# Will this change to a Trainium2 kernel pass its check?

The kernel runs 3 model parts in a row (gptneo, difft, gpt2xl) on the 8 cores of one Trainium2 chip. It is written with Tile and Bass and kept as a source tree under src/, which a build step joins into one file. The check builds it, runs it in the instruction-level simulator with the race detector on, and compares the outputs with a reference. The source before the change passes.

## The change

~~~diff
--- a/src/common/exchange.py
+++ b/src/common/exchange.py
@@ -29,8 +29,6 @@
         self._send(piece, send, rearrange="R p S f -> S p R f")
     def gather(self, piece, send):
         self._send(piece, send, repeat="R p f -> S p R f")
-    def gather_rows(self, piece, send):
-        self._send(piece, send, repeat="R p f -> S R p f")
     def wait(self, engine, piece):
         if piece in self.arrived:
             (sem, count), tile = self.arrived.pop(piece), self.tiles[piece][:]
--- a/src/common/output.py
+++ b/src/common/output.py
@@ -1,18 +1,33 @@
+from src.common import rank0
 from src.common.evac import evac
 from src.common.transpose import turn
 from src.common.types import BF16
-def own_tokens(ctx, which, y, width, tiles, own, rows):
-    nc, n, k = ctx.nc, len(tiles) * own, width // 128
-    recv = nc.dram_tensor(f"rows_{which}_{tiles[0]}", [8, n, width], BF16)
-    exchange = ctx.mesh.open(f"rows_{which}_{tiles[0]}", [recv])
-    for d in range(0, k, 4):
-        bank = turn(ctx, [y[:, d + j, :] for j in range(4)], 128, n)
-        evac(ctx, rows[:, d * 128 : (d + 4) * 128].rearrange("p (b r) -> p b r", b=4), bank)
-        yield True
-    exchange.gather_rows(0, rows[:])
-    yield True
-    exchange.wait(nc.sync, 0)
-    out = ctx.outs[which]
-    for j, g in enumerate(tiles):
-        nc.sync.dma_start(out=out[g * 128 : (g + 1) * 128, :].rearrange("(r i) d -> r i d", r=8), in_=recv[:, j * own : (j + 1) * own, :])
+class Output:
+    def __init__(self, ctx, which, name, n, width):
+        self.ctx, self.which, self.name, self.n, self.width = ctx, which, name, n, width
+        self.rows = ctx.arena.new(name, [n, width], BF16)
+        self.recv = ctx.nc.dram_tensor("recv_" + name.replace(".", "_"), [8, n, width], BF16)
+    def turn(self, y, count):
+        for d in range(0, count // 128, 4):
+            blocks = range(d, min(d + 4, count // 128))
+            bank = turn(self.ctx, [y[:, k, :] for k in blocks], 128, self.n)
+            evac(self.ctx, self.rows[:, d * 128 : (d + len(blocks)) * 128].rearrange("p (b r) -> p b r", r=128), bank)
+            yield True
+        rest = count % 128
+        if rest:
+            evac(self.ctx, self.rows[:, count - rest : count], turn(self.ctx, [y[0:rest, count // 128, :]], rest, self.n)[:, 0, :])
+            yield True
+    def store(self, pieces):
+        for own, cores, out in pieces:
+            self.ctx.nc.sync.dma_start(out=out, in_=self.recv[0:cores, own, :])
+def send(ctx, name, outputs):
+    return rank0.send(ctx.mesh, name, [(o.recv, o.rows[:]) for o in outputs])
+def store(ctx, name, outputs, arrival, pieces):
+    with ctx.tc.If(ctx.pid == 0):
+        for o in outputs:
+            ctx.mesh.await_(ctx.nc.sync, f"{name}_{o.which}_{o.n}", *arrival, o.recv[:, :, :])
+        for o, p in zip(outputs, pieces):
+            o.store(p)
+def token_tiles(ctx, which, tiles, own):
+    return [(slice(j * own, (j + 1) * own), 8, ctx.outs[which][g * 128 : (g + 1) * 128, :].rearrange("(r i) d -> r i d", r=8)) for j, g in enumerate(tiles)]
 
--- /dev/null
+++ b/src/common/rank0.py
@@ -0,0 +1,29 @@
+from functools import cache
+from concourse.libnrt import ArmIdentity, PhysicalAddress, get_dma_mask_from_physical, logical_to_physical_core_id
+from src.common.types import CORES
+CORE_IDS = 512
+NODE = 128
+def route(arm):
+    rank = arm.logical % CORES
+    target = logical_to_physical_core_id(arm.logical - rank, arm.node_id_4)
+    return rank, PhysicalAddress.from_phys(target, node_id=arm.node_id_4), get_dma_mask_from_physical(int(arm) % NODE, target)
+@cache
+def arrivals():
+    totals = {}
+    for k in range(NODE):
+        arm = ArmIdentity(k, n=NODE)
+        totals[arm.logical // CORES] = totals.get(arm.logical // CORES, 0) + route(arm)[2].bit_count()
+    assert len(set(totals.values())) == 1, totals
+    return totals[0]
+def send(mesh, name, blocks):
+    nc = mesh.ctx.nc
+    arrived = mesh.ctx.tc.alloc_semaphore(f"rank0_{name}", fresh=True)
+    local = mesh.ctx.tc.alloc_semaphore(f"rank0_sent_{name}")
+    tensors = [t for recv, rows in blocks for t in (recv[:, :, :], rows)]
+    with mesh.section(f"rank0_{name}", tensors):
+        for arm in nc.gpsimd.switch_core_id(n=CORE_IDS):
+            rank, target, engines = route(arm)
+            for recv, rows in blocks:
+                nc.gpsimd.remote_dma(recv[rank, :, :], rows, arrived, local, pid=target.pnc, routing_id=target.rid, dma_engine_mask=engines)
+    return arrived, arrivals() * len(blocks)
+
--- a/src/difft/finish.py
+++ b/src/difft/finish.py
@@ -1,11 +1,8 @@
-from src.common import output
 from src.common.types import BF16
-from src.difft.config import CHUNKS, D, KD, OWN, slots
+from src.difft.config import KD, slots
 def finish(ctx, c):
     a, n = ctx.arena, slots(c)
     y = a.new(f"d.y.{c}", [128, KD, n], BF16)
     yield from ctx.ex[f"d.d.{c}"].sums(y)
     ctx.nc.vector.tensor_add(out=y[:], in0=y[:], in1=a[f"d.x1.{c}"][:])
-def out(ctx, c):
-    yield from output.own_tokens(ctx, 1, ctx.arena[f"d.y.{c}"], D, CHUNKS[c], OWN, ctx.arena.new(f"d.nat.{c}", [slots(c), D], BF16))
 
--- a/src/difft/qkv.py
+++ b/src/difft/qkv.py
@@ -8,8 +8,8 @@
     view = bank.rearrange("p (h two a) -> p h two a", h=4, two=2)
     cos = trig[:, 0, g, :].unsqueeze(1).unsqueeze(1).broadcast_to([128, 4, 2, 48])
     sin = trig[:, 1, g, :].unsqueeze(1).broadcast_to([128, 4, 48])
-    by_cos = ctx.work.tile([128, 4, 2, 48], F32, name="by_cos", tag="by_cos", bufs=1)
-    by_sin = ctx.work.tile([128, 4, 2, 48], F32, name="by_sin", tag="by_sin", bufs=1)
+    by_cos = ctx.sums.tile([128, 4, 2, 48], F32, name="by_cos", tag="centred")
+    by_sin = ctx.sums.tile([128, 4, 2, 48], F32, name="by_sin", tag="scaled")
     out = ctx.work.tile([128, 4, 2, 48], BF16, name="turned", tag="turned")
     nc.vector.tensor_tensor(out=by_cos[:], in0=view, in1=cos, op=ALU.mult)
     nc.vector.tensor_tensor(out=by_sin[:, :, 0, :], in0=view[:, :, 1, :], in1=sin, op=ALU.mult)
--- a/src/gpt2xl/config.py
+++ b/src/gpt2xl/config.py
@@ -7,17 +7,17 @@
 OWN, OWNERS = 8, 6
 SLOTS = KD * OWN
 BUFFERS = {
-    "x.wqkv": (KD * 3 * QKV * 2, "d.ab", "x.a"),
-    "x.wo": (2 * D * 2, "d.ab", "x.a"),
+    "x.wqkv": (KD * 3 * QKV * 2, "d.qb", "x.a"),
+    "x.wo": (2 * D * 2, "d.qb", "x.a"),
     "x.wup": (KD * HID * 2, "d.ub", "x.f"),
     "x.wdn": (KF * D * 2, "d.ub", "x.f"),
     "x.cols": (91 * 4, "g.qa", "end"),
     "x.cols.rows": (256, "load", "g.qa"),
     "x.mask": (4, "load", "x.a"),
-    "x.raw": (RAW * STAGE * 512, "g.ob", "g.ob"),
-    "x.kT": (2 * B * PITCH * 2, "g.ob", "x.a"),
-    "x.v": (B * 256 * 2, "d.ab", "x.a"),
-    "x.qz": (6 * ZPITCH * 2, "d.ab", "x.a"),
+    "x.raw": (RAW * STAGE * 512, "g.ob", "g.fa"),
+    "x.kT": (2 * B * PITCH * 2, "g.fa", "x.a"),
+    "x.v": (B * 256 * 2, "d.fa", "x.a"),
+    "x.qz": (6 * ZPITCH * 2, "d.fa", "x.a"),
     "x.x3": (SLOTS * 2, "d.qb", "x.a"),
     "x.hs": (SLOTS * 2, "d.qb", "x.a"),
     "x.h": (8 * SLOTS * 2, "d.qb", "x.a"),
@@ -37,7 +37,6 @@
     "x.rd": (8 * SLOTS * 2, "d.db", "end"),
     "x.y": (SLOTS * 2, "end", "end"),
     "x.rows": (D * 2, "end", "end"),
-    "x.all": (8 * D * 2, "end", "end"),
 }
 EXCHANGES = {
     "x.h0": ("tokens", "x.hs", "x.h", KD, OWN, 1),
--- a/src/gpt2xl/ffn.py
+++ b/src/gpt2xl/ffn.py
@@ -1,9 +1,7 @@
-from src.common.evac import evac
 from src.common.matmul import weights_still
 from src.common.norm import blocks
-from src.common.transpose import turn
 from src.common.types import ACTF, BF16
-from src.gpt2xl.config import B, D, HID, KD, KF, OWN, OWNERS
+from src.gpt2xl.config import B, D, HID, KD, KF, OWN
 from src.gpt2xl.oproj import partial
 from src.gpt2xl.qkv import sequences
 def up(ctx):
@@ -18,17 +16,7 @@
     w, hid, rows = ctx.xw["dn"], ctx.arena["x.hid"], dict(blocks(HID))
     yield from partial(ctx, "x.d", range(KF), lambda k, d, n: w(k)[:, d * 128 : d * 128 + n], lambda k: hid[0 : rows[k], k, :])
 def finish(ctx):
-    a, nc, n = ctx.arena, ctx.nc, OWN
-    y, rows, every = a.new("x.y", [128, KD, n], BF16), a.new("x.rows", [n, D], BF16), a.new("x.all", [n, 8, D], BF16)
-    exchange = ctx.mesh.open("x.all", [every])
+    y = ctx.arena.new("x.y", [128, KD, OWN], BF16)
     yield from ctx.ex["x.d"].sums(y)
-    nc.vector.tensor_add(out=y[:], in0=y[:], in1=a["x.x1"][:])
-    for d0, d1 in ((0, 8), (8, 12)):
-        evac(ctx, rows[:, d0 * 128 : d1 * 128].rearrange("p (b r) -> p b r", r=128), turn(ctx, [y[:, d, :] for d in range(d0, d1)], 128, n))
-    evac(ctx, rows[:, 1536:1600], turn(ctx, [y[0:64, 12, :]], 64, n)[:, 0, :])
-    yield True
-    exchange.gather(0, rows[:])
-    yield True
-    exchange.wait(nc.sync, 0)
-    nc.sync.dma_start(out=ctx.outs[2].rearrange("(r j) d -> j r d", j=n), in_=every[:, 0:OWNERS, :])
+    ctx.nc.vector.tensor_add(out=y[:], in0=y[:], in1=ctx.arena["x.x1"][:])
 
--- a/src/gptneo/finish.py
+++ b/src/gptneo/finish.py
@@ -1,8 +1,7 @@
-from src.common import output
 from src.common.norm import norm
 from src.common.types import BF16
 from src.difft import config as difft
-from src.gptneo.config import CHUNKS, D, KD, OWN, slots
+from src.gptneo.config import KD, slots
 def sums(ctx, c):
     yield from ctx.ex[f"g.d.{c}"].sums(ctx.arena.new(f"g.y.{c}", [128, KD, slots(c)], BF16))
 def finish(ctx, c):
@@ -10,7 +9,4 @@
     first, m = difft.first_slot(c), difft.slots(c)
     nc.vector.tensor_add(out=y[:], in0=y[:], in1=a[f"g.x1.{c}"][:])
     yield from norm(ctx, ctx.ex[f"d.h0.{c}"], y[:, 0 : difft.KD, first : first + m], difft.D, m, difft.EPS, ctx.d("g_a"))
-def out(ctx, c):
-    a = ctx.arena
-    yield from output.own_tokens(ctx, 0, a[f"g.y.{c}"], D, CHUNKS[c], OWN, a.new(f"g.nat.{c}", [slots(c), D], BF16))
 
--- a/src/schedule.py
+++ b/src/schedule.py
@@ -1,9 +1,10 @@
-from src.common import consts
+from src.common import consts, output
 from src.common.order import chain, part, run, weave
+from src.common.output import Output, token_tiles
 from src.common.shared import open_exchange
-from src.difft import attn as d_attn, ffn as d_ffn, finish as d_finish, load as d_load, oproj as d_oproj, qkv as d_qkv
-from src.gpt2xl import attn as x_attn, ffn as x_ffn, load as x_load, oproj as x_oproj, qkv as x_qkv
-from src.gptneo import attn as g_attn, ffn as g_ffn, finish as g_finish, load as g_load, oproj as g_oproj, qkv as g_qkv
+from src.difft import attn as d_attn, config as d_config, ffn as d_ffn, finish as d_finish, load as d_load, oproj as d_oproj, qkv as d_qkv
+from src.gpt2xl import attn as x_attn, config as x_config, ffn as x_ffn, load as x_load, oproj as x_oproj, qkv as x_qkv
+from src.gptneo import attn as g_attn, config as g_config, ffn as g_ffn, finish as g_finish, load as g_load, oproj as g_oproj, qkv as g_qkv
 def start(c):
     g_load.rows(c)
     consts.make(c)
@@ -29,37 +30,51 @@
     weave(g_qkv.qkv(c, "b"), (chain(g_attn.attention(c, "a"), g_oproj.project(c, "a")), 1, 1))
 def g_ob(c):
     x_load.first_keys(c)
-    weave(g_attn.attention(c, "b"), (x_load.keys(c), 2, 0.7), (g_oproj.middle(c, "a"), 3, 1.5))
+    weave(g_attn.attention(c, "b"), (g_oproj.middle(c, "a"), 3, 1.5))
     run(g_oproj.project(c, "b"))
 def g_fa(c):
-    weave(chain(g_ffn.up(c, "a"), g_ffn.down(c, "a")), (g_oproj.middle(c, "b"), 6, 2.5), (g_finish.sums(c, "a"), 23, 4))
+    weave(chain(g_ffn.up(c, "a"), g_ffn.down(c, "a")), (x_load.keys(c), 1, 2.4), (g_oproj.middle(c, "b"), 7, 2.5), (g_finish.sums(c, "a"), 25, 4))
 def g_ub(c):
     d_load.weights1(c)
-    weave(g_ffn.up(c, "b"), (g_finish.finish(c, "a"), 4, 1), (d_qkv.qkv(c, "a"), 11, 1.5))
+    weave(g_ffn.up(c, "b"), (g_finish.finish(c, "a"), 5, 1), (d_qkv.qkv(c, "a"), 11, 1.5))
 def g_db(c):
     d_load.weights2(c)
-    weave(g_ffn.down(c, "b"), (chain(d_attn.attention(c, "a"), d_oproj.project(c, "a")), 1, 1.2), (g_finish.sums(c, "b"), 7, 4), (d_oproj.middle(c, "a"), 14, 1))
+    weave(g_ffn.down(c, "b"), (chain(d_attn.attention(c, "a"), d_oproj.project(c, "a")), 1, 1.2), (g_finish.sums(c, "b"), 9, 4), (d_oproj.middle(c, "a"), 15, 1))
 def d_fa(c):
+    x_load.values(c)
     weave(chain(d_ffn.up(c, "a"), d_ffn.down(c, "a")), (g_finish.finish(c, "b"), 1, 3))
 def d_qb(c):
+    x_load.weights1(c)
     weave(d_qkv.qkv(c, "b"), (chain(d_finish.finish(c, "a"), x_qkv.first_norm(c)), 5, 1.5))
 def d_ab(c):
-    x_load.weights1(c)
-    x_load.values(c)
     weave(d_attn.attention(c, "b"), (x_qkv.qkv(c), 1, 0.6))
     run(d_oproj.project(c, "b"))
 def x_a(c):
     weave(chain(x_attn.attention(c), x_oproj.project(c)), (d_oproj.middle(c, "b"), 4, 3))
 def d_ub(c):
+    c.stream.gate(c.ex["d.h1.b"].exchange.arrived[1])
     x_load.weights2(c)
     x_load.weights3(c)
-    weave(d_ffn.up(c, "b"), (x_oproj.middle(c), 3, 2), (chain(g_finish.out(c, "a"), g_finish.out(c, "b"), d_finish.out(c, "a")), 2, 0.7))
+    c.out = [Output(c, 0, f"g.nat.{k}", g_config.slots(k), g_config.D) for k in "ab"] + [Output(c, 1, "d.nat.a", d_config.slots("a"), d_config.D)]
+    turns = [o.turn(c.arena[y], o.width) for o, y in zip(c.out, ("g.y.a", "g.y.b", "d.y.a"))]
+    weave(d_ffn.up(c, "b"), (x_oproj.middle(c), 3, 2), (chain(*turns), 2, 0.7))
+    c.out_sent = output.send(c, "first", c.out)
 def d_db(c):
     run(d_ffn.down(c, "b"))
+    tiles = [token_tiles(c, 0, g_config.CHUNKS[k], g_config.OWN) for k in "ab"] + [token_tiles(c, 1, d_config.CHUNKS["a"], d_config.OWN)]
+    output.store(c, "first", c.out, c.out_sent, tiles)
 def x_f(c):
     weave(chain(x_ffn.up(c), x_ffn.down(c)), (d_finish.finish(c, "b"), 8, 4))
 def end(c):
-    run(d_finish.out(c, "b"), x_ffn.finish(c))
+    y1, y2 = Output(c, 1, "d.nat.b", d_config.slots("b"), d_config.D), Output(c, 2, "x.rows", x_config.OWN, x_config.D)
+    run(y1.turn(c.arena["d.y.b"], y1.width))
+    sent = output.send(c, "second", [y1])
+    run(x_ffn.finish(c))
+    run(y2.turn(c.arena["x.y"], y2.width))
+    last = output.send(c, "third", [y2])
+    output.store(c, "second", [y1], sent, [token_tiles(c, 1, d_config.CHUNKS["b"], d_config.OWN)])
+    rows = c.outs[2].rearrange("(r j) d -> r j d", j=x_config.OWN)
+    output.store(c, "third", [y2], last, [[(slice(0, x_config.OWN), x_config.OWNERS, rows)]])
 PHASES = [
     ("load", ("g.h0.a", "g.h0.b"), lambda c: start(c)),
     ("g.qa", (), lambda c: g_qa(c)),
~~~

## Review

The change replaces the own_tokens output path with remote sends to core 0, moves several gpt2xl buffers to other phases and shares difft rotary scratch tiles. How does src/common/exchange.py define the mesh, its section method, await_ and the gather paths, and which semaphores do they use?

~~~text
$ cat -n src/common/exchange.py | sed -n '1,75p'
1	from contextlib import contextmanager
2	from src.common.types import GROUPS
3	RING = 8
4	IN_FLIGHT = 2
5	class Exchange:
6	    def __init__(self, mesh, name, tiles):
7	        self.mesh, self.name, self.tiles, self.waited, self.arrived = mesh, name, tiles, False, {}
8	        ctx = mesh.ctx
9	        self.ready = ctx.tc.alloc_semaphore(f"ready_{name}", fresh=True)
10	        with mesh.section(f"open_{name}", [t[:] for t in tiles]):
11	            signal = ctx.nc.gpsimd.remote_sem_update_broadcast(self.ready, mesh.signalled, release=[t[:] for t in tiles], bir_kernel_barrier=GROUPS if mesh.first else None)
12	        self.all_ready = signal.ins.remote_sem_inc()
13	        mesh.signals += signal.ins.local_sem_inc()
14	        mesh.first = False
15	    def _send(self, piece, send, **pattern):
16	        mesh, tile = self.mesh, self.tiles[piece]
17	        mesh.retire()
18	        arrived = mesh.ctx.tc.alloc_semaphore(f"got_{self.name}_{piece}", fresh=True)
19	        slot = mesh.slot()
20	        local = mesh.sent[slot]
21	        with mesh.section(f"send_{self.name}_{piece}", [tile[:], send]):
22	            if not self.waited:
23	                mesh.ctx.nc.gpsimd.wait_ge(self.ready, self.all_ready)
24	            go = mesh.ctx.nc.gpsimd.remote_dma_broadcast_einops(tile[:], send, arrived, local, **pattern)
25	        self.waited, self.arrived[piece] = True, (arrived, go.ins.remote_sem_inc())
26	        mesh.counts[slot] += go.ins.local_sem_inc()
27	        mesh.flying.append((mesh.phase, f"{self.name}_{piece}", slot, mesh.counts[slot], send))
28	    def scatter(self, piece, send):
29	        self._send(piece, send, rearrange="R p S f -> S p R f")
30	    def gather(self, piece, send):
31	        self._send(piece, send, repeat="R p f -> S p R f")
32	    def gather_rows(self, piece, send):
33	        self._send(piece, send, repeat="R p f -> S R p f")
34	    def wait(self, engine, piece):
35	        if piece in self.arrived:
36	            (sem, count), tile = self.arrived.pop(piece), self.tiles[piece][:]
37	            self.mesh.await_(engine, f"{self.name}_{piece}", sem, count, tile)
38	class Mesh:
39	    def __init__(self, ctx):
40	        self.ctx, self.first, self.count, self.phase, self.flying = ctx, True, 0, 0, []
41	        self.signals, self.signalled = 0, ctx.tc.alloc_semaphore("signalled")
42	        self.ring = [ctx.tc.alloc_semaphore(f"step_{i}") for i in range(RING)]
43	        self.sent, self.counts, self.sends = [ctx.tc.alloc_semaphore(f"sent_{i}") for i in range(RING)], [0] * RING, 0
44	    def _step(self):
45	        self.count += 1
46	        return self.ring[self.count % RING]
47	    def slot(self):
48	        self.sends += 1
49	        while any(f[2] == self.sends % RING for f in self.flying):
50	            self.retire(len(self.flying) - 1)
51	        return self.sends % RING
52	    @contextmanager
53	    def section(self, name, tensors):
54	        step = self._step()
55	        with self.ctx.tc.tile_critical(name=name, done={(step, 1): tensors}):
56	            yield
57	            self.ctx.nc.gpsimd.nop().then_inc(step, 1)
58	    def await_(self, engine, name, sem, count, tensor):
59	        step = self._step()
60	        with self.ctx.tc.tile_critical(name=f"wait_{name}", done={(step, 1): [tensor]}):
61	            engine.clobber_nop([engine.lower_ap(tensor)])
62	            engine.wait_ge(sem, count).then_inc(step, 1)
63	    def retire(self, keep=IN_FLIGHT):
64	        while self.flying and (len(self.flying) > keep or self.flying[0][0] < self.phase):
65	            _, name, slot, count, send = self.flying.pop(0)
66	            self.await_(self.ctx.nc.gpsimd, f"sent_{name}", self.sent[slot], count, send)
67	    def next_phase(self):
68	        self.retire(len(self.flying))
69	        self.phase += 1
70	    def close(self):
71	        self.retire(0)
72	        with self.section("close", []):
73	            self.ctx.nc.gpsimd.wait_ge(self.signalled, self.signals)
74	    def open(self, name, tiles):
75	        return Exchange(self, name.replace(".", "_"), tiles)
~~~

Mesh.section guards only the tensors passed to it, and Exchange.wait pops arrived. The change calls gate with arrived[1] of the exchange of d.h1.b: which pieces does src/common/shared.py send, and when is an arrived entry popped?

~~~text
$ cat -n src/common/shared.py | sed -n '1,50p'
1	from src.common.types import BF16
2	def _tiles(ctx, name, shape, pieces):
3	    size = 2
4	    for s in shape:
5	        size *= s
6	    return [ctx.arena.piece(name, p * size, [128, *shape], BF16) for p in range(pieces)]
7	class Gathered:
8	    def __init__(self, ctx, send, recv, k, n, pieces):
9	        self.ctx, self.pieces, self.per, self.n = ctx, pieces, k // pieces, n
10	        self.mine = _tiles(ctx, send, (self.per, n), pieces)
11	        self.all = _tiles(ctx, recv, (8, self.per * n), pieces)
12	        self.exchange = ctx.mesh.open(recv, self.all)
13	    def own(self, p):
14	        return self.mine[p]
15	    def span(self, p):
16	        return p * self.per, (p + 1) * self.per
17	    def send(self, p):
18	        self.exchange.gather(p, self.mine[p][:].rearrange("p k n -> p (k n)"))
19	    def received(self, p):
20	        self.exchange.wait(self.ctx.nc.vector, p)
21	        return self.all[p][:].rearrange("p r (k n) -> p r k n", n=self.n)
22	    def __call__(self, k):
23	        self.exchange.wait(self.ctx.nc.tensor, k // self.per)
24	        return self.all[k // self.per][:].rearrange("p r (k n) -> p r k n", n=self.n)[:, :, k % self.per, :]
25	class Summed:
26	    def __init__(self, ctx, send, recv, k, n, pieces):
27	        self.ctx, self.pieces, self.per, self.n = ctx, pieces, k // pieces, n
28	        self.parts = _tiles(ctx, send, (8, self.per, n), pieces)
29	        self.all = _tiles(ctx, recv, (8, self.per * n), pieces)
30	        self.exchange = ctx.mesh.open(recv, self.all)
31	    def out(self, d):
32	        return self.parts[d // self.per][:, :, d % self.per, :]
33	    def filled(self, d):
34	        if d % self.per == self.per - 1:
35	            p = d // self.per
36	            self.exchange.scatter(p, self.parts[p][:].rearrange("p s d n -> p s (d n)"))
37	    def sums(self, y):
38	        for p in range(self.pieces):
39	            out = y[:, p * self.per : (p + 1) * self.per, :].rearrange("p k n -> p (k n)")
40	            self.exchange.wait(self.ctx.nc.vector, p)
41	            add, recv = self.ctx.nc.vector.tensor_add, self.all[p]
42	            add(out=recv[:, 0:4, :], in0=recv[:, 0:4, :], in1=recv[:, 4:8, :])
43	            add(out=recv[:, 0:2, :], in0=recv[:, 0:2, :], in1=recv[:, 2:4, :])
44	            add(out=out, in0=recv[:, 0, :], in1=recv[:, 1, :])
45	            if p < self.pieces - 1:
46	                yield True
47	KINDS = {"tokens": Gathered, "sums": Summed}
48	def open_exchange(ctx, name):
49	    kind, *plan = ctx.plans[name]
50	    ctx.ex[name] = KINDS[kind](ctx, *plan)
~~~

The phases draw their generators through weave, chain and run. How does src/common/order.py count steps, so that changed counts and positions can be worked through?

~~~text
$ cat -n src/common/order.py | sed -n '1,23p'
1	def run(*stages):
2	    for stage in stages:
3	        for _ in stage:
4	            pass
5	def weave(main, *sides):
6	    due = [float(start) for _, start, _ in sides]
7	    open_ = [True] * len(sides)
8	    for unit, _ in enumerate(main, 1):
9	        for n, (stage, _, every) in enumerate(sides):
10	            while open_[n] and unit >= due[n]:
11	                open_[n] = next(stage, None) is not None
12	                due[n] += every
13	    for n, (stage, _, _) in enumerate(sides):
14	        if open_[n]:
15	            run(stage)
16	def chain(*stages):
17	    for stage in stages:
18	        yield from stage
19	def part(stage, units):
20	    for _ in range(units):
21	        if next(stage, None) is None:
22	            return
23	        yield True
~~~

What lifetimes and sizes do the buffers in src/difft/config.py have, in particular d.y, d.nat and the exchange d.h1.b with its piece count?

~~~text
$ cat -n src/difft/config.py | sed -n '1,57p'
1	T, D, HID, E, VE = 512, 1536, 512, 96, 192
2	KD, KF = D // 128, HID // 128
3	EPS, SCALE, OUT_SCALE, LAM0 = 1e-5, 0.102062073, 0.4, 0.6
4	CHUNKS = {"a": (0,), "b": (1, 2, 3)}
5	OWN = 16
6	def tokens(c):
7	    return 128 * len(CHUNKS[c])
8	def slots(c):
9	    return OWN * len(CHUNKS[c])
10	def first_slot(c):
11	    return OWN if c == "a" else 0
12	_AT = {"a": dict(rd0="d.fa", h01="g.db", o1="d.fa", dn1="d.qb", mid1="d.fa", h0="g.ub", qkv="g.ub", att="g.db", o="g.db", mid="g.db", up="d.fa", dn="d.fa", fin="d.qb", out="d.ub", out1="d.db"),
13	       "b": dict(rd0="d.ub", h01="d.qb", o1="x.a", dn1="x.f", mid1="d.ub", h0="d.fa", qkv="d.qb", att="d.ab", o="d.ab", mid="x.a", up="d.ub", dn="d.db", fin="x.f", out="end", out1="end")}
14	def _per_chunk(name, size, first, last):
15	    return {f"d.{name}.{c}": (size(c), _AT[c].get(first, first), _AT[c].get(last, last)) for c in CHUNKS}
16	BUFFERS = {
17	    "d.wqkv": (KD * 576 * 2, "g.ub", "d.qb"),
18	    "d.wo": (2 * D * 2, "g.ub", "d.ab"),
19	    "d.wgu": (KD * 2 * HID * 2, "g.db", "d.ub"),
20	    "d.wdn": (KF * D * 2, "g.db", "d.db"),
21	    "d.cols": (24 * 4, "g.qa", "x.a"),
22	    "d.cols.rows": (256, "load", "g.qa"),
23	    "d.raw": (768 + 384, "load", "g.qa"),
24	    "d.trig": (4 * 2 * 48 * 2, "load", "d.qb"),
25	    "d.gh": (VE * 4, "g.qa", "d.ab"),
26	    "d.cut": (4, "g.qa", "d.ab"),
27	    "d.kT": (2 * T * 2, "g.ub", "d.ab"),
28	    "d.v": (4 * VE * 2, "g.ub", "d.ab"),
29	    **_per_chunk("h0s", lambda c: KD * slots(c) * 2, "h0", "h01"),
30	    **_per_chunk("h0", lambda c: KD * tokens(c) * 2, "h0", "qkv"),
31	    **_per_chunk("h0n", lambda c: KD * tokens(c) * 2, "qkv", "qkv"),
32	    **_per_chunk("qT", lambda c: 2 * tokens(c) * 2, "qkv", "att"),
33	    **_per_chunk("mixT", lambda c: 2 * tokens(c) * 2, "att", "o"),
34	    **_per_chunk("so", lambda c: KD * tokens(c) * 2, "o", "o1"),
35	    **_per_chunk("ro", lambda c: KD * tokens(c) * 2, "o", "mid"),
36	    **_per_chunk("yo", lambda c: KD * slots(c) * 2, "mid", "mid"),
37	    **_per_chunk("x1", lambda c: KD * slots(c) * 4, "mid", "fin"),
38	    **_per_chunk("hs", lambda c: KD * slots(c) * 2, "mid", "mid1"),
39	    **_per_chunk("hag", lambda c: KD * tokens(c) * 2, "mid", "up"),
40	    **_per_chunk("hid", lambda c: KF * tokens(c) * 2, "up", "dn"),
41	    **_per_chunk("sd", lambda c: KD * tokens(c) * 2, "rd0", "dn1"),
42	    **_per_chunk("rd", lambda c: KD * tokens(c) * 2, "rd0", "fin"),
43	    **_per_chunk("y", lambda c: KD * slots(c) * 2, "fin", "end"),
44	    **_per_chunk("nat", lambda c: D * 2, "out", "out1"),
45	}
46	EXCHANGES = {}
47	for _c in CHUNKS:
48	    EXCHANGES[f"d.h0.{_c}"] = ("tokens", f"d.h0s.{_c}", f"d.h0.{_c}", KD, slots(_c), 2)
49	    EXCHANGES[f"d.o.{_c}"] = ("sums", f"d.so.{_c}", f"d.ro.{_c}", KD, slots(_c), 2)
50	    EXCHANGES[f"d.h1.{_c}"] = ("tokens", f"d.hs.{_c}", f"d.hag.{_c}", KD, slots(_c), 2)
51	    EXCHANGES[f"d.d.{_c}"] = ("sums", f"d.sd.{_c}", f"d.rd.{_c}", KD, slots(_c), 2)
52	_ALL = ("core_a", "core_b", "hbm")
53	SHARDS = {
54	    **{f"difft_w_{n}": (None, _ALL) for n in ("q", "k", "v", "mgate", "mup")},
55	    "difft_w_o": (_ALL, None),
56	    "difft_w_mdown": (_ALL, None),
57	}
~~~

Where do the libraries define switch_core_id, remote_dma, alloc_semaphore with fresh, ArmIdentity and the DMA mask functions that rank0.py calls?

~~~text
$ grep -rnE 'def (switch_core_id|remote_dma|alloc_semaphore|get_dma_mask_from_physical|logical_to_physical_core_id|from_phys|tile_critical|clobber_nop|If)\b|class (ArmIdentity|PhysicalAddress)' lib/concourse
(library or docs, not printed)
~~~

rank0.send allocates local without a wait in the diff. The grep pointed to lib/concourse/tile.py line 1108. Does remote_dma itself track completion of the source read?

~~~text
$ cat -n lib/concourse/tile.py | sed -n '1085,1164p'
(library or docs, not printed)
~~~

rank0.send names a local semaphore and nothing in the diff waits for it, so the rows tiles may be open to overwrite. Both by_cos and by_sin move to the sums pool, under the tags centred and scaled. In src/common/norm.py, where does norm yield while such tiles still have readers to come?

~~~text
$ cat -n src/common/norm.py | sed -n '1,60p'
1	from src.common.rsqrt import rsqrt
2	from src.common.types import ACTF, ALU, AXIS, BF16, F32
3	def blocks(count):
4	    return [(k, min(128, count - 128 * k)) for k in range(-(-count // 128))]
5	def spread(column, n):
6	    return column.unsqueeze(2).broadcast_to([column.shape[0], column.shape[1], n])
7	def over_blocks(row, k):
8	    return row.unsqueeze(1).broadcast_to([row.shape[0], k, row.shape[1]])
9	def column_sums(ctx, x, count, n):
10	    bank = ctx.mm("st")[:, 0:n]
11	    todo = blocks(count)
12	    for k, p in todo:
13	        ctx.nc.tensor.matmul(bank, lhsT=ctx.arena["c.ones16"][0:p, :], rhs=x[0:p, k, :], start=k == 0, stop=k == len(todo) - 1)
14	    return bank
15	def parts(count, k0=0, k1=None):
16	    full, rest = divmod(count, 128)
17	    k1 = full + bool(rest) if k1 is None else k1
18	    return [(128, slice(k0, min(k1, full)))] + ([(rest, slice(full, full + 1))] if rest and k1 > full else [])
19	def rsqrt_of(ctx, sums, count, eps, n):
20	    v = ctx.small.tile([128, n], F32, name="var", tag="var", bufs=2)
21	    ctx.nc.vector.tensor_scalar(out=v[:], in0=sums, scalar1=1.0 / count, scalar2=eps, op0=ALU.mult, op1=ALU.add)
22	    return rsqrt(ctx, v[:])
23	def mean_of(ctx, x16, count, n, plus=None):
24	    mean = ctx.small.tile([128, n], F32, name="mean", tag="mean", bufs=2)
25	    sums = column_sums(ctx, x16, count, n)
26	    if plus is None:
27	        ctx.nc.vector.tensor_scalar_mul(out=mean[:], in0=sums, scalar1=1.0 / count)
28	    else:
29	        ctx.nc.vector.scalar_tensor_tensor(out=mean[:], in0=sums, scalar=1.0 / count, in1=plus, op0=ALU.mult, op1=ALU.add)
30	    return mean
31	def norm(ctx, out, x, count, n, eps, gain, bias=None, mean=None):
32	    nc, k = ctx.nc, -(-count // 128)
33	    c = x
34	    if mean is not None:
35	        c = ctx.sums.tile([128, k, n], F32, name="centred", tag="centred")
36	        for p, ks in parts(count):
37	            nc.vector.tensor_tensor(out=c[0:p, ks, :], in0=x[0:p, ks, :], in1=over_blocks(mean[0:p, :], ks.stop - ks.start), op=ALU.subtract)
38	    sq = ctx.sums.tile([128, k, n], BF16, name="squares", tag="squares")
39	    for p, ks in parts(count):
40	        nc.scalar.activation(out=sq[0:p, ks, :], in_=c[0:p, ks, :], func=ACTF.Square)
41	    yield True
42	    r = rsqrt_of(ctx, column_sums(ctx, sq, count, n), count, eps, n)
43	    scaled = ctx.sums.tile([128, k, n], F32, name="scaled", tag="scaled")
44	    for piece in range(out.pieces):
45	        k0, k1 = out.span(piece)
46	        for p, ks in parts(count, k0, k1):
47	            own = out.own(piece)[0:p, ks.start - k0 : ks.stop - k0, :]
48	            part = scaled[0:p, ks, :]
49	            nc.vector.tensor_tensor(out=part, in0=c[0:p, ks, :], in1=over_blocks(r[0:p, :], ks.stop - ks.start), op=ALU.mult)
50	            nc.vector.tensor_tensor(out=own if bias is None else part, in0=part, in1=spread(gain[0:p, ks], n), op=ALU.mult)
51	            if bias is not None:
52	                nc.vector.tensor_tensor(out=own, in0=part, in1=spread(bias[0:p, ks], n), op=ALU.add)
53	        out.send(piece)
54	def mean_f32(ctx, out, x, count, n):
55	    nc = ctx.nc
56	    total = ctx.small.tile([128, n], F32, name="block_sum", tag="block_sum", bufs=2)
57	    nc.vector.tensor_reduce(out=total[:], in_=x.rearrange("p k n -> p n k"), axis=AXIS.X, op=ALU.add)
58	    bank = ctx.mm("st")[:, 0:n]
59	    nc.tensor.matmul(bank, lhsT=ctx.arena["c.ones"][:], rhs=total[:], start=True, stop=True)
60	    nc.vector.tensor_scalar_mul(out=out, in0=bank, scalar1=1.0 / count)
~~~

In norm, centred is held across the yield in line 41. Where does src/difft/qkv.py call the rotary function whose scratch tiles change tags, and where does the generator yield?

~~~text
$ cat -n src/difft/qkv.py | sed -n '1,43p'
1	from src.common.evac import evac
2	from src.common.matmul import tokens_still
3	from src.common.transpose import turn
4	from src.common.types import ALU, BF16, F32
5	from src.difft.config import CHUNKS, E, KD, OWN, SCALE, T, VE, tokens
6	def rotate(ctx, g, bank):
7	    nc, trig = ctx.nc, ctx.arena["d.trig"]
8	    view = bank.rearrange("p (h two a) -> p h two a", h=4, two=2)
9	    cos = trig[:, 0, g, :].unsqueeze(1).unsqueeze(1).broadcast_to([128, 4, 2, 48])
10	    sin = trig[:, 1, g, :].unsqueeze(1).broadcast_to([128, 4, 48])
11	    by_cos = ctx.work.tile([128, 4, 2, 48], F32, name="by_cos", tag="by_cos", bufs=1)
12	    by_sin = ctx.work.tile([128, 4, 2, 48], F32, name="by_sin", tag="by_sin", bufs=1)
13	    out = ctx.work.tile([128, 4, 2, 48], BF16, name="turned", tag="turned")
14	    nc.vector.tensor_tensor(out=by_cos[:], in0=view, in1=cos, op=ALU.mult)
15	    nc.vector.tensor_tensor(out=by_sin[:, :, 0, :], in0=view[:, :, 1, :], in1=sin, op=ALU.mult)
16	    nc.vector.tensor_tensor(out=by_sin[:, :, 1, :], in0=view[:, :, 0, :], in1=sin, op=ALU.mult)
17	    nc.vector.tensor_tensor(out=out[:, :, 0, :], in0=by_cos[:, :, 0, :], in1=by_sin[:, :, 0, :], op=ALU.subtract)
18	    nc.vector.tensor_tensor(out=out[:, :, 1, :], in0=by_cos[:, :, 1, :], in1=by_sin[:, :, 1, :], op=ALU.add)
19	    return out[:].rearrange("p h two a -> p h (two a)")
20	def qkv(ctx, c):
21	    a, nc = ctx.arena, ctx.nc
22	    if c == "a":
23	        a.new("d.kT", [E, 2, T], BF16)
24	        a.new("d.v", [128, 4, VE], BF16)
25	    qT = a.new(f"d.qT.{c}", [E, 2, tokens(c)], BF16)
26	    rows = a.new(f"d.h0n.{c}", [128, KD, tokens(c)], BF16)
27	    h0 = ctx.ex[f"d.h0.{c}"]
28	    for p in range(h0.pieces):
29	        (k0, k1), view = h0.span(p), h0.received(p)
30	        for j in range(len(CHUNKS[c])):
31	            out = rows[:, k0:k1, j * 128 : (j + 1) * 128].rearrange("p k (r i) -> p r k i", r=8)
32	            (nc.vector.tensor_copy if (j + p) % 2 else nc.scalar.copy)(out=out, in_=view[:, :, :, j * OWN : (j + 1) * OWN])
33	    for j, g in enumerate(CHUNKS[c]):
34	        def done(col, bank):
35	            if col:
36	                evac(ctx, a["d.v"][:, g, :], bank)
37	                return
38	            turned = rotate(ctx, g, bank)
39	            view = turn(ctx, [turned[:, h, :] for h in range(4)], 128, E)
40	            evac(ctx, qT[:, :, j * 128 : (j + 1) * 128], view[:, 0:2, :], scale=SCALE)
41	            evac(ctx, a["d.kT"][:, :, g * 128 : (g + 1) * 128], view[:, 2:4, :])
42	        yield from tokens_still(ctx, lambda k: rows[:, k, j * 128 : (j + 1) * 128], 128, range(KD), [(0, 2 * VE, "mm"), (2 * VE, VE, "at")],
43	                     lambda k, col: ctx.dw["qkv"](k)[:, col : col + (VE if col else 2 * VE)], done)
~~~

Which yields and tile uses has first_norm in src/gpt2xl/qkv.py, which the phase d.qb weaves with the second difft projection?

~~~text
$ cat -n src/gpt2xl/qkv.py | sed -n '1,40p'
1	from src.common.matmul import weights_still
2	from src.common.norm import blocks, mean_f32, mean_of, norm, spread
3	from src.common.types import ALU, BF16, F32
4	from src.gpt2xl.config import B, D, EPS, GROUP, KD, OWN, OWNERS, PAST, QKV, SCALE
5	def first_norm(ctx):
6	    a, nc, n = ctx.arena, ctx.nc, OWN
7	    x3, h = a.new("x.x3", [128, KD, n], BF16), ctx.ex["x.h0"]
8	    nc.gpsimd.memset(x3[:, KD - 1, :], 0.0)
9	    nc.gpsimd.memset(h.own(0)[:, KD - 1, :], 0.0)
10	    odd = a["d.y.a"][:].rearrange("p k (j two) -> p k j two", two=2)[:, :, :, 1]
11	    nc.vector.tensor_copy(out=x3[:, 0:12, :], in_=odd)
12	    nc.vector.tensor_copy(out=x3[0:64, 12, :], in_=odd[0:64, 0, :])
13	    yield from norm(ctx, h, x3, D, n, EPS, ctx.x("g_a"), ctx.x("b_a"), mean_of(ctx, x3, D, n))
14	    yield True
15	    x3b = a.new("x.x3b", [128, KD, n], F32)
16	    nc.vector.tensor_tensor(out=x3b[:], in0=x3[:], in1=spread(ctx.x("b_o"), n), op=ALU.add)
17	    mean_f32(ctx, a.new("x.mean", [128, n], F32)[:], x3b[:], D, n)
18	def sequences(gathered):
19	    rows = dict(blocks(D))
20	    return lambda k: gathered(k)[0 : rows[k], 0:OWNERS, :]
21	def qkv(ctx):
22	    a, nc = ctx.arena, ctx.nc
23	    qT, vT = a.new("x.qT", [128, 2, B], F32), a.new("x.vT", [128, 2, B], F32)
24	    kT, qz = a["x.kT"], a["x.qz"]
25	    def done(m, bank):
26	        what, pair = m
27	        bias = ctx.x(f"b_{what}", pair)
28	        if what == "q":
29	            nc.vector.tensor_scalar(out=qT[:, pair, :], in0=bank, scalar1=bias, scalar2=SCALE, op0=ALU.add, op1=ALU.mult)
30	            for half in range(2):
31	                spots = qz[64 * half : 64 * half + 64, pair, :, :].rearrange("p g (i w) -> p g i w", w=34)[:, :, :, half]
32	                nc.vector.tensor_copy(out=spots, in_=qT[64 * half : 64 * half + 64, pair, :].rearrange("p (g i) -> p g i", i=GROUP))
33	        elif what == "k":
34	            nc.vector.tensor_scalar(out=kT[:, pair, :, PAST], in0=bank, scalar1=bias, scalar2=None, op0=ALU.add)
35	        else:
36	            nc.vector.tensor_scalar(out=vT[:, pair, :], in0=bank, scalar1=bias, scalar2=None, op0=ALU.add)
37	    def weight(k, m):
38	        col = "qkv".index(m[0]) * QKV + m[1] * 128
39	        return ctx.xw["qkv"](k)[:, col : col + 128]
40	    yield from weights_still(ctx, [((what, pair), 128) for what in "qkv" for pair in range(2)], range(KD), weight, sequences(ctx.ex["x.h0"]), B, done)
~~~

How many units does tokens_still in src/common/matmul.py yield per tile, and after which one does done run rotate?

~~~text
$ cat -n src/common/matmul.py | sed -n '1,29p'
1	UNIT = 8
2	def weights_still(ctx, outs, ks, weight, moving, n, done, kind="mm", lead=0, pieces=1):
3	    count, ks = 0, list(ks)
4	    cut = len(ks) // pieces
5	    groups = [outs[:lead]] * bool(lead) + [[o] for o in outs[lead:]]
6	    for group in groups:
7	        banks = [ctx.mm(kind) for _ in group]
8	        for piece in range(pieces if len(group) > 1 else 1):
9	            part = ks[piece * cut : (piece + 1) * cut] if len(group) > 1 else ks
10	            for (m, rows), bank in zip(group, banks):
11	                for k in part:
12	                    ctx.nc.tensor.matmul(bank[0:rows, 0:n], lhsT=weight(k, m), rhs=moving(k), start=k == ks[0], stop=k == ks[-1])
13	                    count += 1
14	                    if k != ks[-1] and count % UNIT == 0:
15	                        yield True
16	                if part[-1] == ks[-1]:
17	                    done(m, bank[0:rows, 0:n])
18	                    if count % UNIT == 0:
19	                        yield True
20	def tokens_still(ctx, tokens, rows, ks, cols, weight, done):
21	    banks = {c: ctx.mm(kind) for c, _, kind in cols}
22	    for i, k in enumerate(ks):
23	        for c, width, _ in cols:
24	            ctx.nc.tensor.matmul(banks[c][0:rows, 0:width], lhsT=tokens(k), rhs=weight(k, c), start=i == 0, stop=i == len(ks) - 1)
25	        if i % 4 == 3 and i < len(ks) - 1:
26	            yield True
27	    for c, width, _ in cols:
28	        done(c, banks[c][0:rows, 0:width])
29	    yield True
~~~

The grep pointed to lib/concourse/tile_rust.pyi line 734 for alloc_semaphore: when is a semaphore freed or cleared while an unawaited local increment may still come?

~~~text
$ cat -n lib/concourse/tile_rust.pyi | sed -n '730,775p'
(library or docs, not printed)
~~~

The stub says that a semaphore from alloc_semaphore is cleared when the context closes, unless free_semaphores does so earlier in a critical section, and Mesh.close waits for the sends in flying and for signalled, not for rank0_sent. The grep pointed to lib/concourse/bass.py line 2170 for switch_core_id: do all arms merge before the nop that increments the step, and is n=512 accepted?

~~~text
$ cat -n lib/concourse/bass.py | sed -n '2168,2240p'
(library or docs, not printed)
~~~

The bass.py lines show that 512 is accepted and that the arms join at an end block, so the nop follows them. The clear of rank0_sent semaphores at context close stands against a pass, the uncomputed arena overlap and the unread output comparison. What does the changed kernel give?

## Verdict

1. The change sends rows to core 0 (rank0.py), moves gpt2xl buffers and moves rotary scratch to ctx.sums.
2. Scratch: norm holds centred over line 41. In d.qb tokens_still yields three units per tile; rotate runs in units 3, 6 and 9. The norm inside first_norm allocates centred after unit 7 and ends after unit 8. No crossing.
3. Gate: d.h1.b has two pieces and its sends are traced in x.a, so arrived[1] should exist before d.ub.
4. Structure: 512 arms are allowed and join before the nop.
5. Risk that weighs most: before, retire (exchange.py 63-66) and close (70-73) awaited sent_i and signalled. rank0.send hands a local semaphore of its own to remote_dma, and nothing in the diff or Mesh.close waits for it. Section lists only the step, reached at issue. tile_rust.pyi 735-737 says the semaphore is cleared when the context closes, unless free_semaphores does so earlier in a critical section, so completion increments, above all those of the third send, are not ordered with that clear: likely a semaphore race.
6. Open: the row tile d.nat.a of d.ub to d.db may be overwritten by x.f or end tiles while being read; the packing was not computed. Masks, arrival totals and whether outputs of cores 1 to 7 are compared were not read either.

Forecast: semaphore race.

## The check

~~~text
tile_stack_gptneo_difft_gpt2xl.py: 39 modules, 1384 lines
E   concourse.bass_interp.WorkerRaceCondition: Worker process crashed during simulation: 2 (exit code 1), 3 (exit code 1), 4 (exit code 1), 5 (exit code 1), 6 (exit code 1), 7 (exit code 1), 8 (exit code 1)
E   Worker 2 raised bass_rust.SemaphoreRace: Pool (I-14455) clears semaphore 191:rank0_sent_first from 48 to 0 but is not ordered after these increments of it, which may then land after it:
E     Pool (I-4310) (incremented it to 16)
E     Pool (I-4311) (incremented it to 32)
E     Pool (I-4312) (incremented it to 48)
E   (The other workers' errors are in this exception's `raised`, and on stderr.)
1 failed
~~~

## Finding the cause

The run confirmed the race at close: Pool clears rank0_sent_first, not ordered after its increments to 16, 32 and 48. Do check.log's messages of the other workers show equal counts for rank0_sent_first on every crashed core, and which other errors appear?

~~~text
$ grep -rnE 'Race|incremented it|clears semaphore|Error|rank0_' check.log
29:bass_rust.SemaphoreRace: Pool (I-14455) clears semaphore 191:rank0_sent_first from 24 to 0 but is not ordered after these increments of it, which may then land after it:
46:bass_rust.SemaphoreRace: Pool (I-14455) clears semaphore 191:rank0_sent_first from 48 to 0 but is not ordered after these increments of it, which may then land after it:
63:bass_rust.SemaphoreRace: Pool (I-14455) clears semaphore 191:rank0_sent_first from 48 to 0 but is not ordered after these increments of it, which may then land after it:
80:bass_rust.SemaphoreRace: Pool (I-14455) clears semaphore 191:rank0_sent_first from 48 to 0 but is not ordered after these increments of it, which may then land after it:
97:bass_rust.SemaphoreRace: Pool (I-14455) clears semaphore 191:rank0_sent_first from 24 to 0 but is not ordered after these increments of it, which may then land after it:
114:bass_rust.SemaphoreRace: Pool (I-14455) clears semaphore 191:rank0_sent_first from 24 to 0 but is not ordered after these increments of it, which may then land after it:
131:bass_rust.SemaphoreRace: Pool (I-14455) clears semaphore 191:rank0_sent_first from 24 to 0 but is not ordered after these increments of it, which may then land after it:
148:E   concourse.bass_interp.WorkerRaceCondition: Worker process crashed during simulation: 2 (exit code 1), 3 (exit code 1), 4 (exit code 1), 5 (exit code 1), 6 (exit code 1), 7 (exit code 1), 8 (exit code 1)
149:E   Worker 2 raised bass_rust.SemaphoreRace: Pool (I-14455) clears semaphore 191:rank0_sent_first from 48 to 0 but is not ordered after these increments of it, which may then land after it:
150:E     Pool (I-4310) (incremented it to 16)
151:E     Pool (I-4311) (incremented it to 32)
152:E     Pool (I-4312) (incremented it to 48)
~~~

By how much does a remote_dma raise its local_sem, as local_sem_inc or as a documented multiple of the mask, in the library?

~~~text
$ grep -rnE 'local_sem_inc|sem_inc.*(engine|mask)|dma_engine_mask' lib/concourse
(library or docs, not printed)
~~~

The grep had pointed to lib/concourse/bass_core_rust.pyi line 242 for the raw remote_dma: what do its parameters and its returned instruction offer for the local count?

~~~text
$ cat -n lib/concourse/bass_core_rust.pyi | sed -n '236,295p'
(library or docs, not printed)
~~~

The grep had pointed to lib/concourse/libnrt.py line 702 for the mask: how does get_dma_mask_from_physical choose engines, so that the number of bits per sender, and so any local count tied to it, is known?

~~~text
$ grep -rnE 'dma_mask|_MASK|mask' lib/concourse/libnrt.py
(library or docs, not printed)
~~~

The log shows totals of 24 on workers with 8 per transfer and 48 on workers with 16, so one constant wait outside the arms cannot fit; libnrt.py gives the mask by source and target. Do library senders derive the local wait count from the mask's bit count?

~~~text
$ grep -rnE 'wait_ge\(.*(local|sent)|bit_count\(\)' lib/concourse/kernels/custom_comms
(library or docs, not printed)
~~~

The library lines showed remote counts formed from the mask's bit count, and two of the waits in the pipelined ring use such a count; for local_sem the log's 8 and 16 per transfer point the same way. What does the check give when each arm waits for its own local total?

The message names Pool clearing rank0_sent_first at the end, unordered with three increments of it, one per block of the send traced in d.ub. Three of the seven logged races clear from 48 and four from 24: 16 or 8 per transfer, likely the bit count of the arm's mask. The new src/common/rank0.py allocates local in send and passes it to remote_dma, and no line waits for it; Mesh.close waits only for the flying sends on sent and for signalled. The old own_tokens path sent through Exchange._send, which put each send into flying, so retire awaited it. The semaphore is cleared at context close, so a late completion could land after the clear. Since the total differs by core, the wait belongs in the arm; it also makes the step mean that the rows have been read.

~~~diff
--- a/src/common/rank0.py
+++ b/src/common/rank0.py
@@ -25,5 +25,6 @@
             rank, target, engines = route(arm)
             for recv, rows in blocks:
                 nc.gpsimd.remote_dma(recv[rank, :, :], rows, arrived, local, pid=target.pnc, routing_id=target.rid, dma_engine_mask=engines)
+            nc.gpsimd.wait_ge(local, engines.bit_count() * len(blocks))
     return arrived, arrivals() * len(blocks)
 
~~~

The clear of rank0_sent_first, rank0_sent_second and rank0_sent_third is ordered behind a Pool wait on each core, so the semaphore race should disappear and the check likely passes. A count above the increments would show as a deadlock on that semaphore.

~~~text
tile_stack_gptneo_difft_gpt2xl.py: 39 modules, 1385 lines
Relative error of output 0 in the simulator: 4.760e-03
Relative error of output 1 in the simulator: 6.751e-03
Relative error of output 2 in the simulator: 8.003e-03
1 passed
~~~

## Why

In the changed kernel, send in src/common/rank0.py handed the semaphore local, named rank0_sent_ plus the send's name, to remote_dma, and no line waited for its increments. Mesh.close waited for the sends in flying and for signalled, which do not include this semaphore. Seven workers raised SemaphoreRace: Pool cleared rank0_sent_first, on worker 2 without being ordered after three listed increments. With one line added, a wait_ge in each arm for engines.bit_count() * len(blocks), the check passed. The first run named only rank0_sent_first, so it does not show separately that the second and third sends race.

In these runs, a send's local increments with no Pool wait before the closing clear failed, while those that Pool awaited in full held.

Read before the verdict: src/common/exchange.py:1-75, src/common/shared.py:1-50, src/common/order.py:1-23, src/difft/config.py:1-57, lib/concourse/tile.py:1085-1164, src/common/norm.py:1-60, src/difft/qkv.py:1-43, src/gpt2xl/qkv.py:1-40, src/common/matmul.py:1-29, lib/concourse/tile_rust.pyi:730-775, lib/concourse/bass.py:2168-2240.
